# Will this change to a Trainium2 kernel pass its check?

The kernel runs 3 model parts in a row (fnetl, yuan, dsdec) on the 8 cores of one Trainium2 chip. It is written with Tile and Bass and kept as a source tree under src/, which a build step joins into one file. The check builds it, runs it in the instruction-level simulator with the race detector on, and compares the outputs with a reference. The source before the change passes.

## The change

~~~diff
--- a/src/common/layout.py
+++ b/src/common/layout.py
@@ -1,11 +1,15 @@
 from src.common.stream import Load
 def cols(block):
     return slice(128 * block, 128 * block + 128)
-def load(kit, place, name, pieces=1):
+def load(kit, place, name, pieces=1, first=0):
     a, src = kit.arena[place], kit.ins[name]
-    blocks = src.shape[0] // 128
-    whole, step = src[:, :].rearrange("(k p) f -> p k f", k=blocks), blocks // pieces
-    return [Load(place, a, a[:, i : i + step, :], whole[:, i : i + step, :]) for i in range(0, blocks, step)]
+    blocks = a.shape[1]
+    whole, step = src[:, :].rearrange("(k p) f -> p k f", p=128), blocks // pieces
+    keys = [f"{place}:{i}" for i in range(pieces)] if pieces > 1 else [place]
+    return [
+        Load(key, a, a[:, i : i + step, :], whole[:, first + i : first + i + step, :])
+        for key, i in zip(keys, range(0, blocks, step))
+    ]
 def paired(first, second):
     return [one for pair in zip(first, second) for one in pair]
 
--- a/src/common/plan.py
+++ b/src/common/plan.py
@@ -60,15 +60,17 @@
     "X1B1": ("W2", 4480, (128, 4, 80), bf),
     "VB": ("W7", 0, (128, 8, 80), bf),
     "Y0T": ("W8", 0, (128, 8, 80), bf),
-    "Y0G": ("F", 8192, (80, 8, 1024), bf),
+    "Y0G": ("D", 0, (80, 8, 1024), bf),
     "SUM0": ("H", 2048, (128, 8, 320), bf),
     "SUM1": ("H", 7168, (128, 8, 320), bf),
     "OUT0": ("OUT", 0, (128, 8, 320), bf),
     "OUT1": ("OUT", 5120, (128, 8, 320), bf),
     "IN0": ("IN", 0, (128, 8, 320), bf),
     "IN1": ("IN", 5120, (128, 8, 320), bf),
-    "WG": ("A", 0, (128, 16, 688), bf),
-    "WU": ("A", 22016, (128, 16, 688), bf),
+    "GATE0": ("A", 0, (128, 8, 688), bf),
+    "UP0": ("A", 11008, (128, 8, 688), bf),
+    "GATE1": ("A", 22016, (128, 8, 688), bf),
+    "UP1": ("A", 33024, (128, 8, 688), bf),
     "WQ": ("B", 0, (128, 16, 256), bf),
     "WK": ("B", 8192, (128, 16, 256), bf),
     "WV": ("B", 16384, (128, 16, 256), bf),
@@ -96,10 +98,9 @@
     "SG": ("W9", 0, (128, 2, 320), bf),
     "Y1T0": ("W8", 0, (128, 8, 40), bf),
     "Y1T1": ("W8", 640, (128, 8, 40), bf),
-    "Y1G0": ("D", 0, (40, 8, 1024), bf),
-    "Y1G1": ("B", 0, (40, 8, 1024), bf),
+    "Y1G": ("B", 0, (40, 8, 2, 1024), bf),
     "Y1R0": ("W11", 0, (128, 1024), bf),
-    "Y1R1": ("W11", 2048, (128, 1024), bf),
+    "Y1R1": ("OUT", 8192, (128, 1024), bf),
     "XM": ("W11", 0, (128, 16, 24), bf),
     "P240": ("W7", 0, (128, 8, 24), bf),
     "P241": ("W7", 384, (128, 8, 24), bf),
--- a/src/dsdec/loads.py
+++ b/src/dsdec/loads.py
@@ -1,6 +1,6 @@
 from src.common import layout
 from src.common.stream import Load
-from src.dsdec.config import HID, KC, MINE, TILES
+from src.dsdec.config import HID, KC, TILES
 def sequence(kit, b):
     a, ins = kit.arena, kit.ins
     whole = ins["dsdec_lat_past"][b].rearrange("(p t) c -> p t c", t=TILES)
@@ -14,13 +14,12 @@
 def latent(kit, place, name):
     return Load(place, kit.arena[place], kit.arena[place][:], kit.ins[name][:, :, :].rearrange("(k p) h e -> p k (h e)", k=KC))
 def early(kit):
-    a, ins, out = kit.arena, kit.ins, sequence(kit, 0) + angles(kit)
+    a, ins, out = kit.arena, kit.ins, angles(kit)
     out += [latent(kit, "WUK", "dsdec_w_uk"), latent(kit, "WUV", "dsdec_w_uv")]
     out += layout.load(kit, "WQ3", "dsdec_w_q") + layout.load(kit, "WKV", "dsdec_w_kv")
     return out + [Load("GCR", a["GCR"], a["GCR"][:, :], ins["dsdec_g_c"][:].unsqueeze(0).to_broadcast([3, 512]))]
 def plan(kit):
-    a, ins = kit.arena, kit.ins
-    out = sum((sequence(kit, b) for b in range(1, MINE)), [])
+    a, ins, out = kit.arena, kit.ins, sequence(kit, 2)
     src = ins["dsdec_w_o"]
     out += [Load("WO3", a["WO3"], a["WO3"][:, h, :], src[128 * h : 128 * h + 128, :]) for h in range(2)]
     out += layout.paired(layout.load(kit, "WG3", "dsdec_w_gate", 4), layout.load(kit, "WU3", "dsdec_w_up", 4))
--- a/src/dsdec/stage_cache.py
+++ b/src/dsdec/stage_cache.py
@@ -1,7 +1,7 @@
 from concourse import mybir
 from src.common.constants import IDENT, TURN_D
 from src.common.layout import cols
-from src.dsdec.config import KC, MINE, TILES
+from src.dsdec.config import KC, TILES
 ALU, BF = mybir.AluOpType, mybir.dt.bfloat16
 FED_AFTER = 4
 def turn_tiles(kit, banks, jobs, **fed):
@@ -18,17 +18,19 @@
         line, engine = (kit.dve, nc.vector) if n % 2 else (kit.act, nc.scalar)
         copy = nc.vector.tensor_copy if n % 2 else nc.scalar.copy
         pe.hold(engine, pe.tick(ins))
-        if n == FED_AFTER:
+        if fed and n == FED_AFTER:
             kit.stream.feed(**fed, after=(pe, pe.n))
         left.append((line, line.tick(copy(dst, out))))
-def turn_first(kit):
+def turn(kit, b, fill=0):
     a, pe, act, dve = kit.arena, kit.pe, kit.act, kit.dve
-    with kit.section("dsdec_turn") as s:
-        turn_tiles(kit, (3, 5, 6, 7), sequence_jobs(kit, 0), until="GCR")
+    with kit.section(f"dsdec_turn{b}") as s:
+        turn_tiles(kit, (4, 7, 5, 6), sequence_jobs(kit, b))
+        if fill:
+            kit.fill(s, 7, fill)
         s.last()
-        s.ends(pe, *a.get("LAT0", "ROT0", "CB"))
-        s.ends(act, *a.get("LATT0", "ROTT0"))
-        s.ends(dve, *a.get("LATT0", "ROTT0"))
+        s.ends(pe, *a.get(f"LAT{b}", f"ROT{b}", "CB"))
+        s.ends(act, *a.get(f"LATT{b}", f"ROTT{b}"))
+        s.ends(dve, *a.get(f"LATT{b}", f"ROTT{b}"))
         s.ends_all(pe, act, dve)
 def run(kit):
     nc, a, pe, act, dve = kit.nc, kit.arena, kit.pe, kit.act, kit.dve
@@ -40,11 +42,11 @@
         m3, cos = a["M3"][:64, 0:64], a["TURN3"][:64, 0:1]
         dve.tick(nc.vector.scalar_tensor_tensor(m3, a["CB"][:64, IDENT : IDENT + 64], cos, a["M3"][:64, 64:128], ALU.mult, ALU.add))
         jobs = [(a["WUKT"][:, h, :], [a["WUK"][:, k, 128 * h : 128 * h + 128] for k in range(KC)], 128) for h in range(2)]
-        turn_tiles(kit, range(8), sum((sequence_jobs(kit, b) for b in range(1, MINE)), jobs), size=16.2)
+        turn_tiles(kit, range(7), jobs + sequence_jobs(kit, 2), size=16.2)
         s.last()
-        s.ends(pe, *a.get("WUK", "LAT1", "ROT1", "LAT2", "ROT2", "CB"))
-        s.ends(act, *a.get("WUKT", "LATT1", "ROTT1", "LATT2", "ROTT2"))
-        s.ends(dve, *a.get("WUKT", "LATT1", "ROTT1", "LATT2", "ROTT2", "QP", "M3", "TURN3"))
+        s.ends(pe, *a.get("WUK", "LAT2", "ROT2", "CB"))
+        s.ends(act, *a.get("WUKT", "LATT2", "ROTT2"))
+        s.ends(dve, *a.get("WUKT", "LATT2", "ROTT2", "QP", "M3", "TURN3"))
         s.ends_all(pe, act, dve)
 def sequence_jobs(kit, b):
     a, jobs = kit.arena, []
--- a/src/fnetl/stage_ffn.py
+++ b/src/fnetl/stage_ffn.py
@@ -47,7 +47,7 @@
 def down(kit, s, filled, folds):
     nc, a, pe, act, dve = kit.nc, kit.arena, kit.pe, kit.act, kit.dve
     free = []
-    kit.stream.hold(nc.tensor, "WD1")
+    kit.stream.hold(nc.tensor, "WD1:0", "WD1:1")
     for m in range(KD):
         banks = (2 * m % 8, 2 * m % 8 + 1)
         if m >= 4:
--- a/src/fnetl/stage_norm.py
+++ b/src/fnetl/stage_norm.py
@@ -25,7 +25,7 @@
             ins = nc.tensor.transpose(rows[:, 128 * m : 128 * m + 128], a["Y0T"][:, m, :], a["CB"][:, :128])
         pe.hold(nc.scalar, pe.tick(ins))
         act.tick(nc.scalar.copy(a["Y0R"][:ROWS, :], rows))
-        kit.fill(s, 4, 12)
+        kit.fill(s, 4, 26)
         s.ends(act, a["Y0R"])
         s.last()
         s.ends(pe, *a.get("CB", "IDF", "X1R", "VB", "SQ", "SQ2", "ONES_B", "Y0T"))
--- a/src/fnetl/stage_rows.py
+++ b/src/fnetl/stage_rows.py
@@ -11,7 +11,7 @@
         own = kit.ins["fnetl_x"][bass.ds(rank * ROWS, ROWS), :]
         mask = constants.own_mask(kit, rank * 128)
         constants.start_vectors(kit, nc.scalar, [Load("XO", a["XO"], a["XO"][:ROWS, :], own), mask])
-        kit.stream.feed(until="WU1")
+        kit.stream.feed(until="WU1:1")
         nc.scalar.preload_act_table_set(norm.TABLES)
         identity = constants.cast_tables(kit)
         full = dft.own_sums(kit, identity, lambda: constants.turn_vectors(kit, 0))
--- a/src/schedule.py
+++ b/src/schedule.py
@@ -21,7 +21,8 @@
 def run(tc, ins, outs):
     kit = Kit(tc, ins, outs)
     kit.stream.plan(
-        fnetl_loads.plan(kit), yuan_loads.plan(kit), dsdec_loads.early(kit), yuan_loads.down(kit), dsdec_loads.plan(kit)
+        fnetl_loads.plan(kit), yuan_loads.plan(kit), dsdec_loads.sequence(kit, 1), dsdec_loads.sequence(kit, 0),
+        yuan_loads.gate_up(kit, 1), dsdec_loads.early(kit), yuan_loads.down(kit), dsdec_loads.plan(kit),
     )
     fnetl(kit)
     yuan(kit)
@@ -31,10 +32,9 @@
     return (gather(flat(kit.arena[f"{name}{part}"]), kit.arena[f"IN{part}"][:]) for part in range(2))
 def scatter_parts(kit):
     return (scatter(kit.arena[f"OUT{part}"][:], kit.arena[f"SUM{part}"][:]) for part in range(2))
-def store(kit, out, rows, engine):
-    out = out.rearrange("(r p) f -> p r f", r=8)
-    for _ in kit.exchange.on_root([engine.engine]):
-        engine.dma_start(out, rows)
+def store(kit, out, rows):
+    for _ in kit.exchange.on_root([mybir.EngineType.SP]):
+        kit.nc.sync.dma_start(out, rows)
 def fnetl(kit):
     a, exchange = kit.arena, kit.exchange
     stage_rows.run(kit, kit.nc.scalar.partition_id())
@@ -46,16 +46,16 @@
         stage_norm.run(kit)
         exchange.send(gather(flat(a["ZR"]), a["GZ"][:]), gather(a["LNZ"][:, 40:80], a["RATEZ"][:]))
 def yuan(kit):
-    nc, a, exchange, send = kit.nc, kit.arena, kit.exchange, kit.exchange.send
-    with exchange.over(*a.get("Y0G", "SUM0", "SUM1", "IN0", "IN1", "RATE")):
+    a, exchange, send = kit.arena, kit.exchange, kit.exchange.send
+    with exchange.over(*a.get("SUM0", "SUM1", "IN0", "IN1", "RATE")):
         stage_attention.run(kit)
-        send(to_root(a["Y0R"][:80, :], a["Y0G"][:], lambda r: a["Y0G"][:, r, :]))
         send(*scatter_parts(kit))
+        stage_cache.turn(kit, 1, fill=10)
         yuan_norm.run(kit)
         exchange.start(*halves(kit, "H2T"), gather(a["LNR"][:, 80:120], a["RATE"][:]))
-        stage_cache.turn_first(kit)
+        stage_cache.turn(kit, 0)
         exchange.arrive(block=True)
-    store(kit, kit.outs[0][:, :], a["Y0G"][:], nc.gpsimd)
+    yuan_ffn.first(kit)
     yuan_ffn.run(kit)
     last_rows = [gather(flat(a[f"P24{part}"]), a[f"GX{part}"][:]) for part in range(2)]
     rows = [scatter(a[f"OUT{part}"][:], a[f"IN{part}"][:]) for part in range(2)]
@@ -68,17 +68,16 @@
     send(scatter_tokens(a["QS"][:], a["GQ"][:]))
     stage_finish.run(kit, 0)
     kit.tc.no_sync_barrier()
-    rows = [to_root(a[f"Y1R{h}"][:40, :], a[f"Y1G{h}"][:], lambda r, h=h: a[f"Y1G{h}"][:, r, :]) for h in range(2)]
-    contexts = [scatter_rows(a["CTX"][32 * b : 32 * b + 16, :], a["GC"][8 * b : 8 * b + 8]) for b in range(3)]
-    with kit.exchange.over(a["Y1G0"], *(part.dst for part in contexts)):
-        send(rows[0])
-        stage_attend.run(kit)
-        store(kit, kit.outs[1][:, :1024], a["Y1G0"][:], nc.sync)
-        send(*contexts)
+    stage_attend.run(kit)
+    send(*(scatter_rows(a["CTX"][32 * b : 32 * b + 16, :], a["GC"][8 * b : 8 * b + 8]) for b in range(3)))
     stage_finish.run(kit, 1)
     stage_out.run(kit)
-    send(gather(flat(a["OS"]), a["GO"][:]), rows[1])
-    store(kit, kit.outs[1][:, 1024:], a["Y1G1"][:], nc.sync)
+    y0, y1 = a["Y0G"], a["Y1G"]
+    rows = [to_root(a["Y0R"][:80, :], y0[:], lambda r: y0[:, r, :])]
+    rows += [to_root(a[f"Y1R{h}"][:40, :], y1[:, :, h], lambda r, h=h: y1[:, r, h, :]) for h in range(2)]
+    send(gather(flat(a["OS"]), a["GO"][:]), *rows)
+    store(kit, kit.outs[0][:, :].rearrange("(r p) f -> p r f", r=8), y0[:])
+    store(kit, kit.outs[1][:, :].rearrange("(r p) (h f) -> p r h f", r=8, h=2), y1[:])
     dsdec_ffn.run(kit)
     send(*(to_root(flat(a[f"FS{part}"]), a[f"IN{part}"][:], lambda r, part=part: a[f"IN{part}"][:, r, 0:192]) for part in range(2)))
     dsdec_finish.run(kit)
--- a/src/yuan/attend.py
+++ b/src/yuan/attend.py
@@ -128,8 +128,7 @@
     turned = heads[1].turned_leave(full, dve, nc.vector)
     pe.hold(nc.scalar, mixed)
     act.hold(nc.tensor, act.tick(nc.scalar.copy(a["MIX"][:, 0, :], a.bank(MIXED[0], T))))
-    pe.hold(nc.gpsimd, mixed)
-    kit.pool.tick(nc.gpsimd.nop())
+    kit.stream.hold(nc.tensor, "WO")
     for m in range(AHEAD // 2):
         output(0, m)
     dve.hold(nc.tensor, turned)
--- a/src/yuan/loads.py
+++ b/src/yuan/loads.py
@@ -12,8 +12,10 @@
     for place, name in (("WK", "yuan_w_k"), ("WQ", "yuan_w_q"), ("WV", "yuan_w_v")):
         out += layout.load(kit, place, name)
     out += angles(kit) + layout.load(kit, "WO", "yuan_w_o")
-    out += layout.paired(layout.load(kit, "WG", "yuan_w_gate", 4), layout.load(kit, "WU", "yuan_w_up", 4))
-    return out
+    return out + gate_up(kit, 0)
+def gate_up(kit, half):
+    gate, up = (layout.load(kit, f"{place}{half}", name, 2, 8 * half) for place, name in (("GATE", "yuan_w_gate"), ("UP", "yuan_w_up")))
+    return layout.paired(gate, up)
 def down(kit):
     wd, src = kit.arena["WDN"], kit.ins["yuan_w_down"]
     out = [Load("WDN", wd, wd[:, k, :], src[128 * k : 128 * k + 128, :]) for k in range(5)]
--- a/src/yuan/prepare.py
+++ b/src/yuan/prepare.py
@@ -22,9 +22,8 @@
 def turn_angles(kit, banks):
     nc, a, pe, dve = kit.nc, kit.arena, kit.pe, kit.dve
     with kit.section("yuan_angles") as s:
-        kit.fill(s, 7, 12)
+        kit.fill(s, 7, 33)
         kit.stream.feed(13.6, after=(pe, pe.n))
-        kit.fill(s, 7, 21)
         turned = []
         for c, bank in enumerate(banks):
             out = a.bank(bank, 320)
--- a/src/yuan/stage_ffn.py
+++ b/src/yuan/stage_ffn.py
@@ -4,35 +4,54 @@
 from src.yuan.config import FT, KD, LATE, ROWS, T
 SILU, MULT = mybir.ActivationFunctionType.Silu, mybir.AluOpType.mult
 BANKS = ((0, 1), (2, 3), (4, 5), (6, 7))
+AHEAD = 2
 SHORT = FT[-1][1]
+def outputs(kit, m):
+    count, up_from = FT[m][1], 64 if FT[m][1] <= 64 else 0
+    gate, up = (kit.arena.bank(bank, T) for bank in BANKS[m % 4])
+    return gate[:count, :], up[up_from : up_from + count, :]
+def products(kit, m, quarter):
+    a, (first, count), per = kit.arena, FT[m], KD // 4
+    half, at = quarter // 2, per * (quarter % 2)
+    got = a[f"IN{half}"][:].rearrange("p r (k t) -> p r k t", k=KD // 2)
+    for k in range(at, at + per):
+        for out, name in zip(outputs(kit, m), ("GATE", "UP")):
+            ins = kit.nc.tensor.matmul(
+                out, a[f"{name}{half}"][:, k, first : first + count], got[:, :, k, :],
+                start=quarter == 0 and k == 0, stop=quarter == 3 and k == at + per - 1,
+            )
+    return ins
+def first(kit):
+    pe = kit.pe
+    with kit.section("yuan_ffn_first") as s:
+        for m in range(AHEAD):
+            products(kit, m, 0)
+            ins = products(kit, m, 1)
+        pe.tick(ins)
+        s.last()
+        s.ends(pe, *kit.arena.get("IN0", "GATE0", "UP0"))
+        s.ends_all(pe)
 def run(kit):
     nc, a, pe, act, dve = kit.nc, kit.arena, kit.pe, kit.act, kit.dve
     with kit.section("yuan_ffn") as s:
-        parts = [a[f"IN{part}"][:].rearrange("p r (k t) -> p r k t", k=KD // 2) for part in range(2)]
         made = []
-        def outputs(m):
-            count, up_from = FT[m][1], 64 if FT[m][1] <= 64 else 0
-            gate, up = (a.bank(bank, T) for bank in BANKS[m % 4])
-            return gate[:count, :], up[up_from : up_from + count, :]
-        def products(m, part):
-            first, count = FT[m]
-            for k in range(KD // 2):
-                for out, name in zip(outputs(m), ("WG", "WU")):
-                    ins = nc.tensor.matmul(
-                        out, a[name][:, KD // 2 * part + k, first : first + count], parts[part][:, :, k, :],
-                        start=part == 0 and k == 0, stop=part == 1 and k == KD // 2 - 1,
-                    )
-            return ins
-        for m in range(4):
-            ins = products(m, 0)
-            if m == 0:
-                kit.stream.feed(until="WO3", after=(pe, pe.tick(ins)))
-        for m, (first, count) in enumerate(FT):
+        kit.stream.feed(until="WO3", after=(kit.pool, kit.pool.tick(nc.gpsimd.nop())))
+        for m in range(AHEAD, 4):
+            products(kit, m, 0)
+            products(kit, m, 1)
+        for quarter in (2, 3):
+            kit.stream.hold(nc.tensor, f"GATE1:{quarter - 2}", f"UP1:{quarter - 2}")
+            for m in range(4 if quarter == 2 else 1):
+                ins = products(kit, m, quarter)
+        for m, (_, count) in enumerate(FT):
             if m >= 4:
                 dve.hold(nc.tensor, made[m - 4])
-                products(m, 0)
-            full = pe.tick(products(m, 1))
-            (gate, up), scaled, gated = outputs(m), a["GT"][:count, m % 2], a["SG"][:count, m % 2, :]
+                for quarter in range(3):
+                    products(kit, m, quarter)
+            if m:
+                ins = products(kit, m, 3)
+            full = pe.tick(ins)
+            (gate, up), scaled, gated = outputs(kit, m), a["GT"][:count, m % 2], a["SG"][:count, m % 2, :]
             pe.hold(nc.vector, full)
             rate = a["RATE"][:count].rearrange("p r t -> p (r t)")
             over = dve.tick(nc.vector.tensor_tensor(scaled[:, 0, :], gate, rate, MULT))
@@ -45,7 +64,7 @@
             made.append(dve.tick(nc.vector.tensor_tensor(a["HID"][:count, m, :], gated, scaled[:, 1, :], MULT)))
         s.ends(act, a["GT"])
         s.ends(dve, *a.get("GT", "RATE"))
-        s.ends(pe, *a.get("IN0", "IN1", "WG", "WU"))
+        s.ends(pe, *a.get("IN0", "IN1", "GATE0", "UP0", "GATE1", "UP1"))
         kit.stream.feed(10.8, after=(pe, full))
         nc.scalar.preload_act_table_set(norm.TABLES)
         def product(blocks, outs):
--- a/src/yuan/stage_norm.py
+++ b/src/yuan/stage_norm.py
@@ -9,7 +9,7 @@
         z, total = a["ZR"][:], a.bank(2, ROWS)
         for part in range(2):
             fold.start(kit, part, z)
-        kit.fill(s, 4, 35)
+        kit.fill(s, 3, 35)
         full, scaled = [fold.receive(kit, s, part, part) for part in range(2)], []
         banks = [a.bank(part, 320).rearrange("p (m t) -> p m t", m=KZ) for part in range(2)]
         for part, bank in enumerate(banks):
@@ -26,7 +26,7 @@
             act.hold(nc.tensor, squared)
             ins = norm.column_sum(kit, total, a["SQ2"][:, m, :], first=part == 0, last=part == 1)
             if part == 0:
-                kit.fill(s, 4, 4)
+                kit.fill(s, 3, 4)
         pe.hold(nc.scalar, pe.tick(ins))
         norm.inverse_rms(kit, total, ROWS, D)
         s.ends(act, a["LNR"])
~~~

## Review

The diff moves Y0G from region F to region D, splits WG and WU into GATE and UP halves, and moves Y1R1 to OUT. In src/common/plan.py, named by the diff: which tiles share regions D, A, OUT, W8 and W11, and at which offsets?

~~~text
$ cat -n src/common/plan.py | sed -n '1,80p'
1	from concourse import mybir
2	bf, f32 = mybir.dt.bfloat16, mybir.dt.float32
3	REGIONS = {
4	    "K": 7552,
5	    "A": 44032,
6	    "B": 32768,
7	    "C": 24576,
8	    "D": 16384,
9	    "F": 27648,
10	    "H": 12288,
11	    "OUT": 10240,
12	    "IN": 10240,
13	    "W1": 2560,
14	    "W2": 6144,
15	    "W6": 4864,
16	    "W7": 1280,
17	    "W8": 1280,
18	    "W9": 1664,
19	    "W11": 4096,
20	    "W12": 768,
21	    "W13": 2304,
22	}
23	PLACES = {
24	    "CB": ("K", 0, (128, 640), bf),
25	    "ONES_B": ("K", 1280, (128, 128), bf),
26	    "IDF": ("K", 1536, (128, 128), f32),
27	    "VECB": ("K", 2048, (128, 108), bf),
28	    "YGA": ("K", 2272, (128, 16), f32),
29	    "EPS": ("K", 2336, (128, 1), f32),
30	    "TURN3": ("K", 2368, (128, 2), bf),
31	    "COS2": ("K", 2400, (128, 320), bf),
32	    "SIN2": ("K", 3040, (128, 320), bf),
33	    "M3": ("K", 3680, (128, 128), bf),
34	    "STAT": ("K", 4064, (128, 64), f32),
35	    "LNR": ("K", 4320, (128, 160), f32),
36	    "GCR": ("K", 4960, (3, 512), bf),
37	    "QP": ("K", 5984, (128, 5, 3, 32), bf),
38	    "MASK": ("K", 7488, (128, 1), f32),
39	    "ZERO": ("K", 6976, (128, 256), bf),
40	    "X": ("A", 0, (128, 5, 1024), bf),
41	    "CD": ("A", 10240, (128, 8, 1024), bf),
42	    "SD": ("A", 26624, (128, 8, 1024), bf),
43	    "CT": ("C", 0, (128, 2, 640), bf),
44	    "X1R": ("C", 0, (128, 8, 80), f32),
45	    "CTT": ("C", 2560, (128, 5, 160), bf),
46	    "PT": ("C", 4160, (128, 8, 2, 80), bf),
47	    "XO": ("C", 6720, (128, 1024), bf),
48	    "TABF": ("C", 8768, (128, 512), f32),
49	    "VECR": ("C", 10816, (128, 128), bf),
50	    "CSN": ("C", 11584, (80, 2, 4, 64), bf),
51	    "Y0R": ("W11", 2048, (128, 1024), bf),
52	    "H1": ("C", 15360, (128, 4, 640), bf),
53	    "WU1": ("D", 0, (128, 8, 512), bf),
54	    "WD1": ("D", 8192, (128, 4, 1024), bf),
55	    "FOLD": ("H", 0, (128, 4, 256), bf),
56	    "VS": ("W1", 0, (128, 8, 80), f32),
57	    "CV": ("W2", 0, (128, 8, 80), f32),
58	    "SQ": ("W2", 2560, (128, 8, 80), bf),
59	    "X1B0": ("W2", 3840, (128, 4, 80), bf),
60	    "X1B1": ("W2", 4480, (128, 4, 80), bf),
61	    "VB": ("W7", 0, (128, 8, 80), bf),
62	    "Y0T": ("W8", 0, (128, 8, 80), bf),
63	    "Y0G": ("F", 8192, (80, 8, 1024), bf),
64	    "SUM0": ("H", 2048, (128, 8, 320), bf),
65	    "SUM1": ("H", 7168, (128, 8, 320), bf),
66	    "OUT0": ("OUT", 0, (128, 8, 320), bf),
67	    "OUT1": ("OUT", 5120, (128, 8, 320), bf),
68	    "IN0": ("IN", 0, (128, 8, 320), bf),
69	    "IN1": ("IN", 5120, (128, 8, 320), bf),
70	    "WG": ("A", 0, (128, 16, 688), bf),
71	    "WU": ("A", 22016, (128, 16, 688), bf),
72	    "WQ": ("B", 0, (128, 16, 256), bf),
73	    "WK": ("B", 8192, (128, 16, 256), bf),
74	    "WV": ("B", 16384, (128, 16, 256), bf),
75	    "WO": ("B", 24576, (128, 2, 2048), bf),
76	    "WDN": ("C", 0, (128, 6, 2048), bf),
77	    "ZR": ("W12", 0, (128, 8, 40), bf),
78	    "LNZ": ("K", 4960, (128, 80), f32),
79	    "RATEZ": ("W9", 0, (128, 8, 40), f32),
80	    "CRS": ("W1", 0, (128, 2, 320), f32),
~~~

Offsets are bytes: Y0G, 8 x 1024 x 2 = 16384, fills region D (line 8), and Y0R sits in W11 at 2048. The tiles after line 80 are not shown yet. From this file, the rest: what else lies in D, OUT from 8192, W11 and B?

~~~text
$ cat -n src/common/plan.py | sed -n '80,150p'
80	    "CRS": ("W1", 0, (128, 2, 320), f32),
81	    "GZ": ("C", 2560, (128, 8, 320), bf),
82	    "GZC": ("C", 7680, (128, 8, 320), bf),
83	    "PTT": ("D", 0, (128, 2, 3, 320), bf),
84	    "V": ("D", 3840, (128, 3, 256), bf),
85	    "P": ("D", 5376, (128, 2, 3, 320), bf),
86	    "QK": ("D", 9216, (128, 4, 320), bf),
87	    "AB": ("D", 11776, (128, 2, 2, 320), bf),
88	    "MIX": ("D", 14336, (128, 2, 320), bf),
89	    "X2": ("W1", 0, (128, 16, 40), f32),
90	    "GT": ("W2", 0, (128, 2, 2, 320), bf),
91	    "RATE": ("W7", 0, (128, 8, 40), f32),
92	    "SQ2": ("W2", 2560, (128, 16, 40), bf),
93	    "H2T0": ("W2", 3840, (128, 8, 40), bf),
94	    "H2T1": ("W2", 4480, (128, 8, 40), bf),
95	    "HID": ("W6", 0, (128, 6, 320), bf),
96	    "SG": ("W9", 0, (128, 2, 320), bf),
97	    "Y1T0": ("W8", 0, (128, 8, 40), bf),
98	    "Y1T1": ("W8", 640, (128, 8, 40), bf),
99	    "Y1G0": ("D", 0, (40, 8, 1024), bf),
100	    "Y1G1": ("B", 0, (40, 8, 1024), bf),
101	    "Y1R0": ("W11", 0, (128, 1024), bf),
102	    "Y1R1": ("W11", 2048, (128, 1024), bf),
103	    "XM": ("W11", 0, (128, 16, 24), bf),
104	    "P240": ("W7", 0, (128, 8, 24), bf),
105	    "P241": ("W7", 384, (128, 8, 24), bf),
106	    "WG3": ("A", 0, (128, 16, 684), bf),
107	    "WU3": ("A", 21888, (128, 16, 684), bf),
108	    "LATT0": ("B", 0, (128, 4, 1024), bf),
109	    "LATT1": ("B", 8192, (128, 4, 1024), bf),
110	    "LATT2": ("B", 16384, (128, 4, 1024), bf),
111	    "ROTT0": ("B", 24576, (128, 1024), bf),
112	    "ROTT1": ("B", 26624, (128, 1024), bf),
113	    "ROTT2": ("B", 28672, (128, 1024), bf),
114	    "WQ3": ("D", 0, (128, 16, 384), bf),
115	    "WKV": ("D", 12288, (128, 16, 72), bf),
116	    "LAT0": ("F", 0, (128, 8, 512), bf),
117	    "LAT1": ("F", 8192, (128, 8, 512), bf),
118	    "LAT2": ("F", 16384, (128, 8, 512), bf),
119	    "ROT0": ("F", 24576, (128, 8, 64), bf),
120	    "ROT1": ("F", 25600, (128, 8, 64), bf),
121	    "ROT2": ("F", 26624, (128, 8, 64), bf),
122	    "WUK": ("H", 0, (128, 4, 256), bf),
123	    "WUV": ("H", 2048, (128, 4, 256), bf),
124	    "WUKT": ("B", 30720, (128, 2, 512), bf),
125	    "WO3": ("H", 4096, (128, 2, 2048), bf),
126	    "GX0": ("W2", 0, (128, 8, 192), bf),
127	    "GX1": ("W2", 3072, (128, 8, 192), bf),
128	    "X3T": ("W12", 0, (128, 16, 24), bf),
129	    "GO": ("OUT", 0, (128, 8, 384), bf),
130	    "X4": ("W1", 0, (128, 16, 24), f32),
131	    "DR": ("W2", 0, (128, 576), f32),
132	    "SQ3": ("W2", 2560, (128, 16, 24), bf),
133	    "H3T": ("W2", 3840, (128, 16, 24), bf),
134	    "PR": ("W6", 0, (128, 1040), bf),
135	    "PRT": ("W6", 2080, (128, 9, 96), bf),
136	    "CTX": ("W6", 3808, (128, 512), bf),
137	    "OS": ("W7", 0, (128, 16, 24), bf),
138	    "Y2T": ("W8", 0, (128, 16, 24), bf),
139	    "SG3": ("W9", 0, (128, 6, 24), bf),
140	    "GT3": ("W2", 0, (128, 2, 6, 24), f32),
141	    "FS0": ("W9", 576, (128, 8, 24), bf),
142	    "FS1": ("W9", 960, (128, 8, 24), bf),
143	    "HID3": ("W9", 1344, (128, 6, 24), bf),
144	    "Y2R0": ("W11", 0, (128, 1024), bf),
145	    "Y2R1": ("W11", 2048, (128, 1024), bf),
146	    "QS": ("OUT", 0, (24, 1224), bf),
147	    "GQ": ("OUT", 2464, (24, 1224), bf),
148	    "KT": ("W13", 0, (128, 3), bf),
149	    "GC": ("OUT", 6144, (24, 2, 512), bf),
150	    "GCT": ("W13", 1152, (128, 2, 4, 24), bf),
~~~

Y1G, 8 x 2 x 1024 x 2 = 32768 bytes, fills B over LATT0 to WUKT; Y1R1 lies at 8192 to 10240 inside OUT1. That file did not show the ordering of tiles in a region. The diff calls kit.section, kit.fill and kit.stream: what do these do about order and banks in src/common/kit.py?

~~~text
$ cat -n src/common/kit.py | sed -n '1,80p'
1	from src.common.arena import Arena
2	from src.common.exchange import Exchange
3	from src.common.lines import Line
4	from src.common.section import Section
5	from src.common.stream import Stream
6	class Kit:
7	    def __init__(self, tc, ins, outs):
8	        self.tc, self.nc, self.ins, self.outs = tc, tc.nc, ins, outs
9	        nc = tc.nc
10	        self.pe = Line(tc, nc.tensor, "pe")
11	        self.act = Line(tc, nc.scalar, "act")
12	        self.dve = Line(tc, nc.vector, "dve")
13	        self.pool = Line(tc, nc.gpsimd, "pool")
14	        self.lines = (self.pe, self.act, self.dve, self.pool)
15	        self.arena = Arena(nc)
16	        self.stream = Stream(tc)
17	        self.exchange = Exchange(tc)
18	    def section(self, name):
19	        return Section(self, name)
20	    def fill(self, s, bank, count):
21	        nc, zero = self.nc, self.arena["ZERO"]
22	        for _ in range(count):
23	            ins = nc.tensor.matmul(self.arena.bank(bank, 256), zero[:, :128], zero[:], start=True, stop=True)
24	        self.pe.tick(ins)
25	        s.ends(self.pe, zero)
~~~

The diff feeds and holds kit.stream with new keys such as WD1:0, GATE1:0 and UP1:1 and calls feed(until=...). In the file that the diff imports Load from: which engine issues the loads, what does feed wait for, and how does hold find its key?

~~~text
$ cat -n src/common/stream.py | sed -n '1,80p'
1	from collections import namedtuple
2	RING = 12
3	Load = namedtuple("Load", "key target dst src")
4	Ticket = namedtuple("Ticket", "section sem value")
5	def kilobytes(load):
6	    return load.dst.free_nbytes() / 1024
7	class Stream:
8	    def __init__(self, tc):
9	        self.nc = tc.nc
10	        self.sems = [tc.alloc_semaphore(f"stream_{i}") for i in range(RING)]
11	        self.counts = [0] * RING
12	        self.turn = 0
13	        self.section = None
14	        self.pending, self.tickets = [], {}
15	        self.side, self.side_count = tc.alloc_semaphore("stream_side"), 0
16	    def enter(self, section):
17	        self.section, self.counts, self.side_count = section, [0] * RING, 0
18	    def plan(self, *lists):
19	        for loads in lists:
20	            self.pending += loads
21	    def feed(self, size=None, *, until=None, after=None):
22	        if after:
23	            after[0].hold(self.nc.sync, after[1])
24	        if until:
25	            size = sum(map(kilobytes, self.pending[: 1 + max(i for i, x in enumerate(self.pending) if x.key == until)]))
26	        while self.pending and size >= kilobytes(self.pending[0]) - 0.01:
27	            load = self.pending.pop(0)
28	            size -= kilobytes(load)
29	            self.start(load)
30	    def aside(self, engine, loads):
31	        for load in loads:
32	            engine.dma_start(load.dst, load.src).then_inc(self.side, 16)
33	        self.side_count += 16 * len(loads)
34	        for load in loads:
35	            self.section.at(self.side, self.side_count, (load.target,))
36	            self.tickets[load.key] = [Ticket(self.section, self.side, self.side_count)]
37	    def start(self, load):
38	        engine = self.nc.sync
39	        i = self.turn % RING
40	        self.turn += 1
41	        if self.counts[i]:
42	            engine.wait_ge(self.sems[i], self.counts[i])
43	        engine.dma_start(load.dst, load.src).then_inc(self.sems[i], 16)
44	        self.counts[i] += 16
45	        self.section.at(self.sems[i], self.counts[i], (load.target,))
46	        self.tickets.setdefault(load.key, []).append(Ticket(self.section, self.sems[i], self.counts[i]))
47	    def hold(self, engine, *keys):
48	        for ticket in (t for key in keys for t in self.tickets[key]):
49	            if ticket.section is self.section:
50	                engine.wait_ge(ticket.sem, ticket.value)
~~~

kit.fill writes one bank with PE and takes no hold on readers; stream.start loads on nc.sync, and hold waits only for tickets of the same section. The new turn() fills bank 7, which is also in its list (4, 7, 5, 6). In src/dsdec/stage_cache.py: how many jobs, which bank does the last one take, and what holds PE before the fill?

~~~text
$ cat -n src/dsdec/stage_cache.py | sed -n '1,70p'
1	from concourse import mybir
2	from src.common.constants import IDENT, TURN_D
3	from src.common.layout import cols
4	from src.dsdec.config import KC, MINE, TILES
5	ALU, BF = mybir.AluOpType, mybir.dt.bfloat16
6	FED_AFTER = 4
7	def turn_tiles(kit, banks, jobs, **fed):
8	    nc, a, pe = kit.nc, kit.arena, kit.pe
9	    left = []
10	    for n, (dst, tiles, rows) in enumerate(jobs):
11	        if n >= len(banks):
12	            line, count = left[n - len(banks)]
13	            line.hold(nc.tensor, count)
14	        width = 128 * len(tiles)
15	        out = a.bank(banks[n % len(banks)], width, rows=rows, dtype=BF)
16	        for j, tile in enumerate(tiles):
17	            ins = nc.tensor.transpose(out[:, 128 * j : 128 * j + 128], tile, a["CB"][:, :128])
18	        line, engine = (kit.dve, nc.vector) if n % 2 else (kit.act, nc.scalar)
19	        copy = nc.vector.tensor_copy if n % 2 else nc.scalar.copy
20	        pe.hold(engine, pe.tick(ins))
21	        if n == FED_AFTER:
22	            kit.stream.feed(**fed, after=(pe, pe.n))
23	        left.append((line, line.tick(copy(dst, out))))
24	def turn_first(kit):
25	    a, pe, act, dve = kit.arena, kit.pe, kit.act, kit.dve
26	    with kit.section("dsdec_turn") as s:
27	        turn_tiles(kit, (3, 5, 6, 7), sequence_jobs(kit, 0), until="GCR")
28	        s.last()
29	        s.ends(pe, *a.get("LAT0", "ROT0", "CB"))
30	        s.ends(act, *a.get("LATT0", "ROTT0"))
31	        s.ends(dve, *a.get("LATT0", "ROTT0"))
32	        s.ends_all(pe, act, dve)
33	def run(kit):
34	    nc, a, pe, act, dve = kit.nc, kit.arena, kit.pe, kit.act, kit.dve
35	    with kit.section("dsdec_prepare") as s:
36	        nc.vector.memset(a["QP"][:], 0.0)
37	        turn = nc.vector.tensor_scalar_mul(a["M3"][:64, 64:128], a["CB"][:64, TURN_D : TURN_D + 64], a["TURN3"][:64, 1:2])
38	        dve.tick(turn)
39	        dve.chain()
40	        m3, cos = a["M3"][:64, 0:64], a["TURN3"][:64, 0:1]
41	        dve.tick(nc.vector.scalar_tensor_tensor(m3, a["CB"][:64, IDENT : IDENT + 64], cos, a["M3"][:64, 64:128], ALU.mult, ALU.add))
42	        jobs = [(a["WUKT"][:, h, :], [a["WUK"][:, k, 128 * h : 128 * h + 128] for k in range(KC)], 128) for h in range(2)]
43	        turn_tiles(kit, range(8), sum((sequence_jobs(kit, b) for b in range(1, MINE)), jobs), size=16.2)
44	        s.last()
45	        s.ends(pe, *a.get("WUK", "LAT1", "ROT1", "LAT2", "ROT2", "CB"))
46	        s.ends(act, *a.get("WUKT", "LATT1", "ROTT1", "LATT2", "ROTT2"))
47	        s.ends(dve, *a.get("WUKT", "LATT1", "ROTT1", "LATT2", "ROTT2", "QP", "M3", "TURN3"))
48	        s.ends_all(pe, act, dve)
49	def sequence_jobs(kit, b):
50	    a, jobs = kit.arena, []
51	    for k in range(KC):
52	        tiles = [a[f"LAT{b}"][:, t, cols(k)] for t in range(TILES)]
53	        jobs.append((a[f"LATT{b}"][:, k, :], tiles, 128))
54	    return jobs + [(a[f"ROTT{b}"][:64, :], [a[f"ROT{b}"][:, t, :] for t in range(TILES)], 64)]
~~~

At line 13 PE waits only on the reader of the bank it reuses. If KC is 4 there are 5 jobs: banks 4, 7, 5, 6, 4, and the hold at n=4 names job 0 (ACT); job 1, copied by DVE, used bank 7. Open hazards: fill against that copy, bank 3 of the norm fill, Y0R and Y1R1 lifetimes, feed order. In src/common/section.py, which kit.py imports: what does a section add to order?

~~~text
$ cat -n src/common/section.py | sed -n '1,75p'
1	class Section:
2	    def __init__(self, kit, name):
3	        self.kit, self.done = kit, {}
4	        self.guard = kit.tc.tile_critical(name=name, done=self.done)
5	    def __enter__(self):
6	        for line in self.kit.lines:
7	            line.n = 0
8	        self.kit.arena.touched.clear()
9	        self.kit.arena.used.clear()
10	        self.kit.stream.enter(self)
11	        self.guard.__enter__()
12	        return self
13	    def ends(self, line, *tensors):
14	        self.at(line.sem, line.n, tensors)
15	    def ends_all(self, *lines):
16	        for line in lines:
17	            self.ends(line, *(self.kit.arena.banks[i] for i in sorted(self.kit.arena.touched)))
18	    def at(self, sem, value, tensors):
19	        self.done.setdefault((sem, value), []).extend(t[:] for t in tensors)
20	    def last(self):
21	        for line in self.kit.lines:
22	            if line.n:
23	                line.chain()
24	                line.tick(line.engine.nop())
25	                self.at(line.sem, line.n, ())
26	    def __exit__(self, *exc):
27	        listed = {t.name for tensors in self.done.values() for t in tensors}
28	        missing = {name for name in self.kit.arena.used if self.kit.arena.placed[name].name not in listed}
29	        assert exc[0] or not missing, f"done= leaves out {sorted(missing)}: the section would drain"
30	        for line in self.kit.lines:
31	            assert exc[0] or not line.n or (line.sem, line.n) in self.done, "last() is missing"
32	        return self.guard.__exit__(*exc)
~~~

Those lines showed that a section records semaphore values at which tensors and touched banks are released, and that last() adds a nop to each line that has ticked, after that line's own count is reached; nothing there orders two engines inside the section. In src/common/lines.py, which kit.py imports Line from: do tick, hold or chain make PE wait for DVE without an explicit hold?

~~~text
$ cat -n src/common/lines.py | sed -n '1,50p'
1	class Line:
2	    def __init__(self, tc, engine, name):
3	        self.engine = engine
4	        self.sem = tc.alloc_semaphore(f"line_{name}")
5	        self.n = 0
6	    def tick(self, instruction):
7	        instruction.then_inc(self.sem, 1)
8	        self.n += 1
9	        return self.n
10	    def hold(self, engine, count=None):
11	        engine.wait_ge(self.sem, self.n if count is None else count)
12	    def chain(self):
13	        self.engine.wait_ge(self.sem, self.n)
~~~

Line adds a wait only where hold or chain names it, so before the fill in turn() the one wait on another engine that these lines give PE is on ACT's first copy. Still to fix: KC, which stage_cache.py imports from dsdec config, and the banks that other fills and holders of the diff's sections use. Which values and bank numbers does src/ show?

~~~text
$ grep -rnE 'KC\b.*=|TILES\b.*= |MINE\b.*= |kit\.fill\(|def bank|banks\[|stream\.feed\(' src
src/common/evacuate.py:11:            outs.append(a.bank(banks[m % len(banks)], 8 * tokens))
src/common/norm.py:26:    low = act.tick(nc.scalar.copy(flat(vb, 0), banks[0]))
src/common/norm.py:27:    moved = act.tick(nc.scalar.copy(flat(vs, 0), banks[0]))
src/common/norm.py:29:    high = dve.tick(nc.vector.tensor_copy(flat(vb, 1), banks[1]))
src/common/norm.py:30:    dve.tick(nc.vector.tensor_copy(flat(vs, 1), banks[1]))
src/common/section.py:17:            self.ends(line, *(self.kit.arena.banks[i] for i in sorted(self.kit.arena.touched)))
src/common/arena.py:30:    def bank(self, i, cols, *, rows=128, at=0, dtype=mybir.dt.float32):
src/common/arena.py:32:        whole = self.banks[i][:]
src/fnetl/stage_rows.py:14:        kit.stream.feed(until="WU1")
src/fnetl/stage_rows.py:20:        count, rate = norm.centered(kit, full, banks, [a.bank(6, 80), a.bank(7, 80)], vec(kit, "fnetl_g_a0"), lambda n: kit.fill(s, 1, n))
src/fnetl/stage_ffn.py:85:        kit.fill(s, BIAS_BANK - 1, 22)
src/fnetl/stage_ffn.py:86:        kit.stream.feed(until="CSN", after=(pe, 3))
src/fnetl/stage_norm.py:14:        fill = lambda n: kit.fill(s, 3, n)
src/fnetl/stage_norm.py:28:        kit.fill(s, 4, 12)
src/dsdec/config.py:2:MINE = B // 8
src/dsdec/config.py:4:KC = LATENT // 128
src/dsdec/config.py:5:TILES = PAST // 128
src/dsdec/stage_out.py:7:        turned = a.bank(2, 2 * KC * B, dtype=mybir.dt.bfloat16).rearrange("p (h k t) -> p h k t", h=2, k=KC)
src/dsdec/stage_cache.py:15:        out = a.bank(banks[n % len(banks)], width, rows=rows, dtype=BF)
src/dsdec/stage_cache.py:22:            kit.stream.feed(**fed, after=(pe, pe.n))
src/dsdec/stage_ffn.py:12:        kit.fill(s, 4, 27)
src/dsdec/stage_finish.py:7:        kit.fill(s, 4, 18)
src/dsdec/stage_attend.py:11:        turned = a.bank(banks[head], (KC + 1) * B, dtype=BF).rearrange("p (k t) -> p k t", t=B)
src/dsdec/stage_attend.py:20:        copy(place[:, 0:KC], turned[:, 0:KC, :].rearrange("p k (b r) -> p k b r", b=MINE))
src/dsdec/stage_attend.py:21:        last = copy(place[:64, KC], turned[:64, KC, :].rearrange("p (b r) -> p b r", b=MINE))
src/dsdec/new_token.py:35:    out = a.bank(turned_bank, 4 * KC, dtype=BF)
src/dsdec/new_token.py:41:    nc.vector.tensor_copy(a["LNT"][:, 0:KC, :], out.rearrange("p (k b) -> p k b", b=4)[:, :, 0:3])
src/yuan/stage_ffn.py:29:                kit.stream.feed(until="WO3", after=(pe, pe.tick(ins)))
src/yuan/stage_ffn.py:49:        kit.stream.feed(10.8, after=(pe, full))
src/yuan/stage_finish.py:11:            kit.stream.feed(until="WD3", after=(kit.pool, sent))
src/yuan/prepare.py:25:        kit.fill(s, 7, 12)
src/yuan/prepare.py:26:        kit.stream.feed(13.6, after=(pe, pe.n))
src/yuan/prepare.py:27:        kit.fill(s, 7, 21)
src/yuan/stage_norm.py:12:        kit.fill(s, 4, 35)
src/yuan/stage_norm.py:29:                kit.fill(s, 4, 4)
src/yuan/attend.py:79:    kit.stream.feed(until="ROT0", after=(kit.pool, kit.pool.tick(nc.gpsimd.nop())))
~~~

KC is LATENT // 128 and the grep listed the fills and feeds, without the value of LATENT; LATT{b} has four k blocks in the plan. The fill against the DVE copy stands open. In docs, found by the word race: how does the detector decide order, and does it cover PSUM?

~~~text
$ grep -rnE '[Rr]ace|vector clock|happens.before' docs
(library or docs, not printed)
~~~

The docs grep gave mostly traces and did not show how the detector judges PSUM, so that stays unshown. The new load() gives keys with a number where pieces exceed 1, so an old name in hold or feed would fail. Over src/: which keys are held or fed, how are WU1, WD1 and WD3 loaded, and which lines still name removed tiles?

~~~text
$ grep -rnE 'stream\.hold\(|until=|layout\.load\(|[^_]load\(kit|"(WU1|WD1|WG|WU|Y1G0|Y1G1|WD3)"|Load\("(WD3|GCR|CSN|WO3)|turn_first|LATENT, |LATENT =|f"(ROT|LAT)' src
src/schedule.py:56:        stage_cache.turn_first(kit)
src/schedule.py:73:    with kit.exchange.over(a["Y1G0"], *(part.dst for part in contexts)):
src/schedule.py:76:        store(kit, kit.outs[1][:, :1024], a["Y1G0"][:], nc.sync)
src/schedule.py:81:    store(kit, kit.outs[1][:, 1024:], a["Y1G1"][:], nc.sync)
src/common/stream.py:21:    def feed(self, size=None, *, until=None, after=None):
src/common/constants.py:53:    kit.stream.hold(nc.tensor, "VECR")
src/common/plan.py:53:    "WU1": ("D", 0, (128, 8, 512), bf),
src/common/plan.py:54:    "WD1": ("D", 8192, (128, 4, 1024), bf),
src/common/plan.py:70:    "WG": ("A", 0, (128, 16, 688), bf),
src/common/plan.py:71:    "WU": ("A", 22016, (128, 16, 688), bf),
src/common/plan.py:99:    "Y1G0": ("D", 0, (40, 8, 1024), bf),
src/common/plan.py:100:    "Y1G1": ("B", 0, (40, 8, 1024), bf),
src/common/layout.py:4:def load(kit, place, name, pieces=1):
src/fnetl/stage_rows.py:14:        kit.stream.feed(until="WU1")
src/fnetl/stage_ffn.py:23:            ins = nc.tensor.matmul(sums[:, m : m + 1], a["WU1"][:, k, cols(m)], column[:, k : k + 1], start=k == 0, stop=k == KD - 1)
src/fnetl/stage_ffn.py:36:                        a.bank(2 * m + h, HALF), a["WU1"][:, 4 * part + k, cols(m)], got[:, 4 * h : 4 * h + 4, k, :],
src/fnetl/stage_ffn.py:50:    kit.stream.hold(nc.tensor, "WD1")
src/fnetl/stage_ffn.py:61:                    a.bank(bank, HALF), a["WD1"][:, k, cols(m)], a["H1"][:, k, HALF * h : HALF * h + HALF],
src/fnetl/stage_ffn.py:86:        kit.stream.feed(until="CSN", after=(pe, 3))
src/fnetl/stage_ffn.py:89:        s.ends(pe, *a.get("IN0", "IN1", "WU1"))
src/fnetl/stage_ffn.py:96:        s.ends(pe, *a.get("H1", "WD1", "VECB"))
src/fnetl/loads.py:16:    out += [tables] + layout.load(kit, "WU1", "fnetl_w_m0up", 2)
src/fnetl/loads.py:17:    return out + layout.load(kit, "WD1", "fnetl_w_m0down", 2)
src/dsdec/config.py:1:B, D, HEADS, LATENT, TURNED, PAST = 24, 2048, 16, 512, 64, 1024
src/dsdec/stage_cache.py:24:def turn_first(kit):
src/dsdec/stage_cache.py:27:        turn_tiles(kit, (3, 5, 6, 7), sequence_jobs(kit, 0), until="GCR")
src/dsdec/stage_cache.py:52:        tiles = [a[f"LAT{b}"][:, t, cols(k)] for t in range(TILES)]
src/dsdec/stage_cache.py:53:        jobs.append((a[f"LATT{b}"][:, k, :], tiles, 128))
src/dsdec/stage_cache.py:54:    return jobs + [(a[f"ROTT{b}"][:64, :], [a[f"ROT{b}"][:, t, :] for t in range(TILES)], 64)]
src/dsdec/stage_attend.py:29:            q, keys = (a["QP"][:, k, b, :], a[f"LATT{b}"][:, k, cols]) if k < KC else (a["QP"][:64, k, b, :], a[f"ROTT{b}"][:64, cols])
src/dsdec/stage_attend.py:88:                p, lat = prt[:, t, 32 * b : 32 * b + 32], a[f"LAT{b}"][:, t, :]
src/dsdec/loads.py:7:    out = [Load(f"LAT{b}", a[f"LAT{b}"], a[f"LAT{b}"][:, t : t + 4], whole[:, t : t + 4]) for t in (0, 4)]
src/dsdec/loads.py:8:    return out + [Load(f"ROT{b}", a[f"ROT{b}"], a[f"ROT{b}"][:], ins["dsdec_rot_past"][b].rearrange("(p t) c -> p t c", t=TILES))]
src/dsdec/loads.py:19:    out += layout.load(kit, "WQ3", "dsdec_w_q") + layout.load(kit, "WKV", "dsdec_w_kv")
src/dsdec/loads.py:20:    return out + [Load("GCR", a["GCR"], a["GCR"][:, :], ins["dsdec_g_c"][:].unsqueeze(0).to_broadcast([3, 512]))]
src/dsdec/loads.py:25:    out += [Load("WO3", a["WO3"], a["WO3"][:, h, :], src[128 * h : 128 * h + 128, :]) for h in range(2)]
src/dsdec/loads.py:26:    out += layout.paired(layout.load(kit, "WG3", "dsdec_w_gate", 4), layout.load(kit, "WU3", "dsdec_w_up", 4))
src/dsdec/loads.py:28:    out += [Load("WD3", wd, wd[:, k, :], src[128 * k : 128 * k + 128, :]) for k in range(5)]
src/dsdec/loads.py:29:    return out + [Load("WD3", wd, wd[: HID - 640, 5, :], src[640:HID, :])]
src/dsdec/stage_queries.py:4:from src.dsdec.config import B, DOWN, HEAD_ROW, KD, LATENT, SCALE
(53 lines in all)
~~~

LATENT is 512 (dsdec/config.py line 1), so KC is 4 and each sequence gives 5 jobs; no held or fed key names a renumbered load beyond those the diff edits. That docs grep left the detector's rule open. In lib/concourse: does it treat PSUM accesses by two engines, and by order of semaphores or by time?

~~~text
$ grep -rnE '[Rr]ace.?[Dd]etect|[Rr]ace condition|detect_race|data race' lib/concourse
(library or docs, not printed)
~~~

The grep pointed to lib/concourse/race_detector.pyi, with sender clocks at line 75 and class RaceDetector at line 112; it did not settle PSUM or time. In that file, at the class: what do its docstrings and parameters say about which memory is covered and what counts as order?

~~~text
$ cat -n lib/concourse/race_detector.pyi | sed -n '105,184p'
(library or docs, not printed)
~~~

The lines read have a method that returns an engine's clock, and they name RaceCondition as an error; PSUM is not named in lines 105 to 184, and its coverage is a guess. On the lines read, fill in turn(1) writes bank 7 while DVE's copy of job 1 may still read it: 5 jobs, banks 4, 7, 5, 6, 4, and one hold on ACT. Does the check on the changed kernel report this?

## Verdict

1. The change moves Y0G, Y1G and Y1R1, splits WG and WU into halves, and adds turn(1, fill=10) before the Yuan norm. turn_first had no fill before.
2. LATENT is 512, so KC is 4 and sequence_jobs gives 4 + 1 = 5 jobs. With banks (4, 7, 5, 6) they take 4, 7, 5, 6, 4. Job 1 fills bank 7 with 8 x 128 bf16 columns, and DVE copies it out because n is odd (stage_cache.py 14 to 19).
3. A PE wait in turn_tiles comes only from lines 11 to 13, for n >= 4: at n=4 it holds on left[0], the ACT copy of bank 4. No wait names left[1].
4. kit.fill(s, 7, 10) then writes bank 7 with PE (kit.py 20 to 25) and holds on nothing. Line.hold and chain are explicit waits, and Section adds releases at its end; s.last() comes after the fill. The fill and DVE's read of bank 7 are therefore unordered.
5. Key names: the edited holds and feeds match WU1:1, WD1:0 and WD1:1; the grep shows WD3, WO3 and GCR keep plain keys.
6. Open, not decided by lines read: Y1R1 at OUT 8192 against the send of OUT1, Y0R's longer life in W11, bank 3 of the norm fill, the store order, and the detector's coverage of PSUM, which is likely.
7. Weightiest risk: step 4. It likely fires as a data race, PE writing against DVE reading.

Forecast: data race.

## The check

~~~text
tile_stack_fnetl_yuan_dsdec.py: 41 modules, 1916 lines
E   concourse.bass_interp.WorkerRaceCondition: Worker process crashed during simulation: 1 (exit code 1), 2 (exit code 1), 3 (exit code 1), 4 (exit code 1), 5 (exit code 1), 6 (exit code 1), 7 (exit code 1), 8 (exit code 1)
E   Worker 1 raised bass_rust.PsumBankConflict: PSUM bank conflict (core 0): PE WRITE(bank7) and the earlier DVE READ(bank7) both use PSUM bank 7, partitions 0-31, and nothing orders them: the earlier instruction is DVE instruction #108 and engine PE is only synchronized with DVE instructions through #107. Two engines may not access one 2048-byte PSUM bank within the same 32-partition quadrant at the same time, reads included and whether or not their bytes overlap (here partitions 0-127 on DVE and 0-127 on PE): the bank is one single-ported RAM per partition and the hardware does not arbitrate. On trn2 the NEFF runs to completion and NRT reports TRAINIUM_NC_ERROR_TYPE_PSUM_COLLISION (NRT_EXEC_COMPLETED_WITH_ERR, code 1004), a colliding read can return corrupted data and a colliding Activation or DVE write is mostly dropped; measured for every pairing of a PE write, an Activation read or write and a DVE read or write in one block, clean across quadrants and across banks. Order the two with a semaphore wait, or put them on different banks. (neuron-cc's scheduler fences such pairs, in a
E   Prior Instruction I-1529 : DVE TensorCopy wait:S[line_pe]>=81 out=[dt.bfloat16@timed_kernel/LATT1_1508_set+1024:[[4096, 128], [1, 1024]]] in=[dt.bfloat16@bank7_set:[[1024, 128], [1, 1024]]]  update:S[line_dve]++1 layer=timed_kernel
E   Current Instruction I-1561 :  PE Matmult out=[dt.float32@bank7_set:[[512, 128], [1, 256]]] in=[dt.bfloat16@timed_kernel/ZERO_176_set:[[256, 128], [1, 256]], dt.bfloat16@timed_kernel/ZERO_176_set:[[256, 128], [1, 128]]] start_tensor_calc=True stop_tensor_calc=True tile_size=(128, 128) tile_position=(0, 0)  layer=timed_kernel
E   Prior READ AP: PhysicalAccessPattern(ap=[[1024, 128], [1, 1024]], offset=0, dtype=dt.bfloat16, dynamic_ap_info=None, memref='bank7', memsetref='bank7_set', shape_register=None, bass_ap=None)
E   Current WRITE AP: PhysicalAccessPattern(ap=[[512, 128], [1, 256]], offset=0, dtype=dt.float32, dynamic_ap_info=None, memref='bank7', memsetref='bank7_set', shape_register=None, bass_ap=None)
E   Prior Instruction Traceback:
E     File "test_sim_stack_fnetl_yuan_dsdec.py", line 1161, in test_tile_stack_fnetl_yuan_dsdec
E       _rtest()
E     File "test_sim_stack_fnetl_yuan_dsdec.py", line 867, in test_tile_stack_fnetl_yuan_dsdec
E       _ret = tile_stack_fnetl_yuan_dsdec_kernel(tc, ins, outs)
E     File "src/main.py:5, in tile_stack_fnetl_yuan_dsdec_kernel
E       schedule__run(tc, ins, outs)
E     File "src/schedule.py:28, in schedule__run
E       schedule__yuan(kit)
E     File "src/schedule.py:53, in schedule__yuan
E       dsdec_stage_cache__turn(kit, 1, fill=10)
E     File "src/dsdec/stage_cache.py:27, in dsdec_stage_cache__turn
E       dsdec_stage_cache__turn_tiles(kit, (4, 7, 5, 6), dsdec_stage_cache__sequence_jobs(kit, b))
E     File "src/dsdec/stage_cache.py:23, in dsdec_stage_cache__turn_tiles
E       left.append((line, line.tick(copy(dst, out))))
E   Current Instruction Traceback:
E     File "test_sim_stack_fnetl_yuan_dsdec.py", line 1161, in test_tile_stack_fnetl_yuan_dsdec
E       _rtest()
E     File "test_sim_stack_fnetl_yuan_dsdec.py", line 867, in test_tile_stack_fnetl_yuan_dsdec
E       _ret = tile_stack_fnetl_yuan_dsdec_kernel(tc, ins, outs)
E     File "src/main.py:5, in tile_stack_fnetl_yuan_dsdec_kernel
E       schedule__run(tc, ins, outs)
E     File "src/schedule.py:28, in schedule__run
E       schedule__yuan(kit)
E     File "src/schedule.py:53, in schedule__yuan
E       dsdec_stage_cache__turn(kit, 1, fill=10)
E     File "src/dsdec/stage_cache.py:29, in dsdec_stage_cache__turn
E       kit.fill(s, 7, fill)
E     File "src/common/kit.py:23, in fill
E       ins = nc.tensor.matmul(self.arena.bank(bank, 256), zero[:, :128], zero[:], start=True, stop=True)
E   (The other workers' errors are in this exception's `raised`, and on stderr.)
1 failed
~~~

## Finding the cause

The check answered yes: the fill at stage_cache.py line 29 writes bank 7 while DVE #108, the copy of job 1, is still unordered with PE. The output shows the report of worker 1 and lists workers 1 to 8 as crashed. In check.log: do the other workers name the same pair and bank, or a second fault?

~~~text
$ grep -rnE 'raised |PSUM bank conflict|RaceCondition|Current Instruction I|Prior Instruction I' check.log
477:E   concourse.bass_interp.WorkerRaceCondition: Worker process crashed during simulation: 1 (exit code 1), 2 (exit code 1), 3 (exit code 1), 4 (exit code 1), 5 (exit code 1), 6 (exit code 1), 7 (exit code 1), 8 (exit code 1)
478:E   Worker 1 raised bass_rust.PsumBankConflict: PSUM bank conflict (core 0): PE WRITE(bank7) and the earlier DVE READ(bank7) both use PSUM bank 7, partitions 0-31, and nothing orders them: the earlier instruction is DVE instruction #108 and engine PE is only synchronized with DVE instructions through #107. Two engi
480:E   Prior Instruction I-1529 : DVE TensorCopy wait:S[line_pe]>=81 out=[dt.bfloat16@timed_kernel/LATT1_1508_set+1024:[[4096, 128], [1, 1024]]] in=[dt.bfloat16@bank7_set:[[1024, 128], [1, 1024]]]  update:S[line_dve]++1 layer=timed_kernel
481:E   Current Instruction I-1561 :  PE Matmult out=[dt.float32@bank7_set:[[512, 128], [1, 256]]] in=[dt.bfloat16@timed_kernel/ZERO_176_set:[[256, 128], [1, 256]], dt.bfloat16@timed_kernel/ZERO_176_set:[[256, 128], [1, 128]]] start_tensor_calc=True stop_tensor_calc=True tile_size=(128, 128) tile_position=(0, 0)  layer
~~~

The log prints the report of worker 1 alone, with I-1529 on DVE and I-1561 on PE, both on bank 7; what the other workers raised is not printed, and the printed lines show no second fault. The remaining question is whether a PE wait for DVE's first tick, placed before the fill, orders that pair and whether anything later in the kernel fails.

The message names PE Matmult I-1561, from kit.fill at src/common/kit.py line 23 called by turn at src/dsdec/stage_cache.py line 29, against DVE TensorCopy I-1529 reading bank 7 into LATT1. In turn(1) the five jobs take banks 4, 7, 5, 6, 4. Job 1 is DVE's first tick and reads bank 7. The one reuse wait in turn_tiles, at job 4, names job 0 on ACT, so PE knows DVE through #107 and not #108. The ten fill products then write bank 7 with no wait on that copy. The change set it off with the added call kit.fill(s, 7, fill) and the list (4, 7, 5, 6), which contains the same bank. The cure holds PE for DVE's first tick before the fill.

~~~diff
--- a/src/dsdec/stage_cache.py
+++ b/src/dsdec/stage_cache.py
@@ -26,6 +26,7 @@
     with kit.section(f"dsdec_turn{b}") as s:
         turn_tiles(kit, (4, 7, 5, 6), sequence_jobs(kit, b))
         if fill:
+            dve.hold(kit.nc.tensor, 1)
             kit.fill(s, 7, fill)
         s.last()
         s.ends(pe, *a.get(f"LAT{b}", f"ROT{b}", "CB"))
~~~

The bank 7 conflict should disappear, because DVE's count of 1 is reached by the copy of job 1 before PE writes the bank, and DVE waits for nothing that follows the fill in this section. The check then likely passes; the lifetimes of Y1R1 and Y0R were not traced to the end.

~~~text
tile_stack_fnetl_yuan_dsdec.py: 41 modules, 1917 lines
Relative error of output 0 in the simulator: 2.731e-03
Relative error of output 1 in the simulator: 6.042e-03
Relative error of output 2 in the simulator: 7.212e-03
1 passed
~~~

## Why

In src/dsdec/stage_cache.py, turn(1) moves five jobs through banks 4, 7, 5, 6, 4. The one reuse wait of turn_tiles there comes at job 4 and names job 0's copy on ACT. Job 1's copy, on DVE, reads bank 7 into LATT1, and PE had no wait on it before the added kit.fill(s, 7, fill) wrote bank 7; worker 1 reported a PsumBankConflict between that write and that read. The run with one line more, dve.hold(kit.nc.tensor, 1) before the fill, passed; PE there waits on line_dve for job 1's tick. To carry away: where turn_tiles reuses a bank, PE waits for the copy of its earlier job, whereas kit.fill contains no such wait, and turn(1)'s fill on bank 7 failed without a wait for DVE's copy and held with one.

Read before the verdict: src/common/plan.py:1-80, src/common/plan.py:80-150, src/common/kit.py:1-80, src/common/stream.py:1-80, src/dsdec/stage_cache.py:1-70, src/common/section.py:1-75, src/common/lines.py:1-50, lib/concourse/race_detector.pyi:105-184.
